# Will this change to a Trainium2 kernel pass its check?

The kernel runs 3 model parts in a row (tinyllama, hgrn, minicpm2) on the 8 cores of one Trainium2 chip. It is written with Tile and Bass and kept as a source tree under src/, which a build step joins into one file. The check builds it, runs it in the instruction-level simulator with the race detector on, and compares the outputs with a reference. The source before the change passes.

## The change

~~~diff
--- a/src/common/arena.py
+++ b/src/common/arena.py
@@ -1,8 +1,8 @@
 import random
 from src.common.timeline import STAGE
 LIMIT = 207 * 1024
-ALIGN = 64
-TRIES = 400
+ALIGN = 32
+TRIES = 2000
 def solve(buffers):
     rows = []
     for name, size, first, last, *slots in buffers:
--- a/src/common/consts.py
+++ b/src/common/consts.py
@@ -6,6 +6,7 @@
     ("ident32", 512, FIRST, LAST),
     ("ones32", 512, FIRST, LAST),
     ("ones", 2, FIRST, LAST),
+    ("warm", 1024, FIRST, LAST),
     ("turn", 256, FIRST, "attn"),
     ("mask", 256, FIRST, "attn"),
     ("landing", 8192, "up2", LAST, 2),
@@ -18,7 +19,7 @@
     ("side", 384, "upA", "proj3", 3),
     ("lift", 384, "upA", "proj3", 2),
     ("sq", 768, "proj", "tail", 2),
-    ("y_own", 1024, "upB", LAST, 2),
+    ("y_own", 1024, "up2", LAST, 2),
 ]
 def _diagonal(nc, t, value, base, columns):
     nc.gpsimd.affine_select(out=t, in_=t, compare_op=ALU.not_equal, fill=value, base=base, pattern=[[-1, columns]], channel_multiplier=1)
@@ -26,6 +27,8 @@
     t = cx.tile(name, [128, 128], dtype)
     cx.nc.gpsimd.memset(t[:], 0.0)
     _diagonal(cx.nc, t[:], 1.0, 0, 128)
+def warm(cx):
+    cx.nc.vector.memset(cx.tile("warm", [128, 512], BF16)[:], 0.0)
 def build(cx):
     nc = cx.nc
     nc.vector.memset(cx.tile("ones32", [128, 128], F32)[:], 1.0)
--- a/src/common/ctx.py
+++ b/src/common/ctx.py
@@ -9,9 +9,10 @@
         self.live, self.turns = {}, {}
         self.pid = self.nc.sync.partition_id()
     def tile(self, name, shape, dtype, chunk=""):
-        offset, step, slots = self.places[name]
-        turn = self.turns.get(name, 0)
-        self.turns[name] = turn + 1
+        place = name + chunk if name + chunk in self.places else name
+        offset, step, slots = self.places[place]
+        turn = self.turns.get(place, 0)
+        self.turns[place] = turn + 1
         size = 2 if dtype == BF16 else 4
         for n in shape[1:]:
             size *= n
--- a/src/common/matmul.py
+++ b/src/common/matmul.py
@@ -1,3 +1,4 @@
+from src.common.ctx import F32
 def accumulate(cx, targets, ktiles, first=True, last=True):
     n, m = len(ktiles), len(targets)
     for i, (k, rhs) in enumerate(ktiles):
@@ -5,4 +6,9 @@
             start, stop = first and i == j == 0, last and i == n - 1 and j == m - 1
             done = cx.nc.tensor.matmul(ps, lhsT=weights(k), rhs=rhs, start=start, stop=stop)
     return done
+def keep_warm(cx, columns, bank):
+    ps = cx.bank([128, 512], F32, (bank,))
+    for at in range(0, columns, 512):
+        n = min(512, columns - at)
+        cx.nc.tensor.matmul(ps[:, :n], lhsT=cx["ident"][:], rhs=cx["warm"][:, :n], start=True, stop=True)
 
--- a/src/common/stream.py
+++ b/src/common/stream.py
@@ -6,7 +6,7 @@
         self.name, self.first, self.last, self.pieces = name, first, last, pieces
     def buffers(self):
         out = []
-        for i, (shape, _) in enumerate(self.pieces):
+        for i, (shape, *_) in enumerate(self.pieces):
             size = 2
             for n in shape[1:]:
                 size *= n
@@ -21,15 +21,17 @@
     def feed(self, *names, count=None):
         for name in names:
             todo = self.loads[name].pieces[len(self.arrived[name]) :]
-            for shape, fill in todo[:count]:
-                self._start(name, shape, fill)
+            for shape, fill, *prepare in todo[:count]:
+                self._start(name, shape, fill, *prepare)
     def hold(self, instruction):
         self.gate = instruction
-    def _start(self, name, shape, fill):
+    def _start(self, name, shape, fill, prepare=None):
         cx, semaphore = self.cx, self.ring[self.turn % RING]
         self.turn += 1
         tile = cx.tile(f"{name}.{len(self.arrived[name])}", shape, BF16)
         parts = fill(cx.ins, tile)
+        if prepare is not None:
+            prepare(cx.nc, tile)
         with cx.tc.tile_critical(name="load", done={(semaphore, 16 * len(parts)): [tile]}):
             section = cx.tc.active_crit_inst
             for dst, src in parts:
--- a/src/hgrn/gates.py
+++ b/src/hgrn/gates.py
@@ -12,7 +12,7 @@
     scale = norm.gathered_row(cx, cx["sums_ally0g" + chunk.name][:OWNERS], chunk.groups, D, "row3", (7,), chunk.name)
     for (name, at), bank in zip(COLUMNS.items(), banks):
         ps[name] = cx.bank([128, n], F32, (bank,))
-        matmul.accumulate(cx, [(ps[name][:], lambda k: cx.stream.ktile("wg2", k)[:, at : at + 128])], ktiles)
+        last = matmul.accumulate(cx, [(ps[name][:], lambda k: cx.stream.ktile("wg2", k)[:, at : at + 128])], ktiles)
         if name == "f0":
             next(scale)
         if name == "f1u1":
@@ -20,7 +20,7 @@
             row = cx["row3" + chunk.name]
             keeps.append(_keep_and_feed(cx, 0, ps["f0"][:], ps["u0"][:], row))
             keeps.append(_keep_and_feed(cx, 1, ps[name][0:64], ps[name][64:128], row))
-        yield
+        yield last
     sides = [cx.tile("side2", [rows, n], BF16) for rows in (128, 64)]
     glu.silu_scaled(cx, ps["y0"][:], row[:], sides[0][:])
     glu.silu_scaled(cx, ps["y1"][64:128], row[64:128], sides[1][:])
--- a/src/hgrn/plan.py
+++ b/src/hgrn/plan.py
@@ -24,7 +24,7 @@
     Load("wg2", "upA", "gatesB", by_ktiles(KT, 640, 4, lambda ins: [(0, ins["hgrn_w_f"]), (256, ins["hgrn_w_u"]), (448, ins["hgrn_w_y"])])),
     Load("wp2", "upA", "proj2B", rows_192("hgrn_w_o_own")),
     Load("wgu2", "gatesA", "proj3", by_ktiles(KT, 1024, 3, lambda ins: [(0, ins["hgrn_w_mgate"]), (512, ins["hgrn_w_mup"])])),
-    Load("wd2", "gatesA", "proj3", by_ktiles(4, 1536, 2, lambda ins: [(0, ins["hgrn_w_mdown"])])),
+    Load("wd2", "upA", "proj3", by_ktiles(4, 1536, 2, lambda ins: [(0, ins["hgrn_w_mdown"])])),
 ]
 def join_ends(cx):
     for t in cx.stream.arrived["wg2"]:
--- a/src/hgrn/project.py
+++ b/src/hgrn/project.py
@@ -8,9 +8,9 @@
     for m in range(2):
         nc.tensor.matmul(ps[:, m], lhsT=cx["bias_o"][:, m * 128 : m * 128 + 128], rhs=cx["ones_row"][:, :n], start=False, stop=False)
     targets = [(ps[:, m], lambda k, m=m: cx.stream.ktile("wp2", k)[:, m * 128 : m * 128 + 128]) for m in range(2)]
-    matmul.accumulate(cx, targets, ktiles(cx["z_full" + chunk.name], cx["z_half" + chunk.name]), first=False)
+    last = matmul.accumulate(cx, targets, ktiles(cx["z_full" + chunk.name], cx["z_half" + chunk.name]), first=False)
     send(cx, chunk, ps, "hgrn_g_m", "xg2", "xn2")
-    yield
+    yield last
     residual.send_sums(cx, chunk, "xg2")
     yield
 def ktiles(full, half):
--- a/src/minicpm2/plan.py
+++ b/src/minicpm2/plan.py
@@ -4,10 +4,10 @@
 from src.minicpm2.config import BLOCKS, KT, PAIRS, SEQS
 BUFFERS = [
     ("kT3", PAIRS * 642 * 2, "mid", "scores"),
-    ("h3", KT * 24 * 2, "qkv3", "qkv3"), ("flat3", 1280, "qkv3", "qkv3"), ("angles3", 128, "in", "qkv3"),
-    ("rot3", 1024, "qkv3", "qkv3", 3), ("turned3", 512, "qkv3", "qkv3"), ("new_v", 128, "in", "mix"),
-    ("qz", 1880, "in", "scores"), ("own3", 48, "in", "mix"), ("spread3", 48, "mix", "mix"),
-    ("p3", 1284, "scores", "mix"), ("pT3", 720, "mix", "mix"), ("p_new", 144, "in", "mix"),
+    ("h3", KT * 24 * 2, "qkv3", "qkv3"), ("flat3", 1280, "qkv3", "qkv3"), ("angles3", 128, "up2", "qkv3"),
+    ("rot3", 1024, "qkv3", "qkv3", 3), ("turned3", 512, "qkv3", "qkv3"), ("new_v", 128, "up2", "mix"),
+    ("qz", 1880, "up2", "scores"), ("own3", 48, "up2", "mix"), ("spread3", 48, "mix", "mix"),
+    ("p3", 1284, "scores", "mix"), ("pT3", 720, "mix", "mix"), ("p_new", 144, "up2", "mix"),
     ("m4", 768, "mix", "mix"), ("mA", 48, "mix", "fin3"), ("mB", 48, "mix", "fin3"),
     ("m_full", 384, "tail", "proj3"), ("m_half", 432, "tail", "proj3"),
     ("xn3", 192, "proj3", "proj3"), ("sq3", 96, "proj3", "proj3"), ("x4", 100, "proj3", "fin3"), ("x4_all", 832, "qkv3", "fin3"),
@@ -27,11 +27,11 @@
     return [(t[:], ins["minicpm2_w_down"].rearrange("(k p) n -> p k n", p=120))]
 LOADS = [
     Load("k_past", "upA", "proj2B", _past("minicpm2_k_past")),
-    Load("wq3", "tail", "qkv3", by_ktiles(KT, 320, 12, lambda ins: [(at, ins["minicpm2_w_" + x]) for at, x in ((0, "q"), (192, "k"), (256, "v"))])),
-    Load("v_past", "tail", "mix", _past("minicpm2_v_past")),
-    Load("wp3", "qkv3", "proj3", rows_192("minicpm2_w_o_own")),
+    Load("wq3", "up2", "qkv3", by_ktiles(KT, 320, 12, lambda ins: [(at, ins["minicpm2_w_" + x]) for at, x in ((0, "q"), (192, "k"), (256, "v"))])),
+    Load("v_past", "gatesB", "mix", _past("minicpm2_v_past")),
+    Load("wp3", "upA", "proj3", rows_192("minicpm2_w_o_own")),
     Load("wgu3", "qkv3", "up3", by_ktiles(KT, 960, 3, lambda ins: [(0, ins["minicpm2_w_gate"]), (480, ins["minicpm2_w_up"])])),
-    Load("wd3", "qkv3", "up3", [([120, 4, 1536], _down)]),
+    Load("wd3", "mix", "up3", [([120, 4, 1536], _down)]),
 ]
 EXCHANGES = {
     "m": ("m", "T", [("m_full", "", [128, 8, SEQS], BF16), ("m_half", "", [128, 9, SEQS], BF16)]),
--- a/src/schedule.py
+++ b/src/schedule.py
@@ -1,5 +1,5 @@
 from concourse import bass, mybir
-from src.common import arena, consts, vectors
+from src.common import arena, consts, matmul, vectors
 from src.common.chunks import A, B, BODY, TAIL
 from src.common.ctx import BF16, F32, Ctx
 from src.common.exchange import Exchange
@@ -27,11 +27,11 @@
         cx.stream = Stream(cx, LOADS)
         with tc.manual_schedule(engines=ORDERED):
             start(cx)
-            tinyllama(cx)
-            hgrn(cx)
+            hgrn(cx, tinyllama(cx))
             minicpm2(cx)
             cx.exchange.finish()
 def start(cx):
+    consts.warm(cx)
     consts.identity(cx, "ident", BF16)
     consts.identity(cx, "ident32", F32)
     inputs.load(cx)
@@ -48,9 +48,7 @@
     go(project1.run(cx, A, 0), project1.run(cx, B, 1))
     up, scale = mlp1.up_by_rows(cx, A), mlp1.row(cx, A)
     cx.stream.hold(some(up, 1))
-    cx.stream.feed("wd1", "wg2", "wp2", "k_past")
-    p1.pad_down(cx)
-    qkv3.prepare(cx)
+    cx.stream.feed("wd1", "wg2", "wp2", "k_past", "wd2", "wp3")
     some(up, 6)
     some(scale, 1)
     some(up, 3)
@@ -59,21 +57,24 @@
     scale, down = mlp1.row(cx, B), mlp1.down(cx, A, ANY)
     some(scale, 1)
     go(up)
-    some(down, 1)
+    up = mlp1.up(cx, B, early=True)
+    some(up, 1)
     go(scale, down)
-def hgrn(cx):
-    up, summed = mlp1.up(cx, B), finish1.reduce(cx, A, 6)
+    return up
+def hgrn(cx, up):
+    summed = finish1.reduce(cx, A, 6)
     some(up, 3)
     some(summed, 1)
     some(up, 1)
     go(summed)
     go(up)
-    cx.stream.feed("wgu2", "wd2")
+    cx.stream.feed("wgu2", count=3)
     p2.join_ends(cx)
     go(gates.run(cx, A, (0, 1, 2, 3, 4)), scan.run(cx, A))
     down, projected = mlp1.down(cx, B, ANY), project2.run(cx, A, 6)
     some(down, 6)
-    some(projected, 1)
+    cx.stream.hold(some(projected, 1))
+    cx.stream.feed("wgu2")
     some(down, 1)
     go(projected, down)
     turning = cache.turn(cx, lambda: cx.spare)
@@ -82,21 +83,24 @@
     summed, up, scale = finish1.reduce(cx, B, 6), mlp2.up(cx, A, A, (0, 1, 4, 5), early=True), mlp2.row(cx, A)
     some(summed, 1)
     some(scale, 1)
-    cx.stream.hold(some(up, 1))
+    some(up, 1)
     go(summed, scale)
     some(up, 1)
-    go(gates.run(cx, B, (0, 1, 2, 3, 4)))
-    go(scan.run(cx, B))
+    gated = gates.run(cx, B, (0, 1, 2, 3, 4))
+    cx.stream.hold(some(gated, 1))
+    cx.stream.feed("v_past")
+    go(gated, scan.run(cx, B))
     consts.landings(cx)
+    qkv3.prepare(cx)
     go(up, mlp2.down(cx, A, ANY))
     projected = project2.run(cx, B, 6)
-    some(projected, 1)
+    cx.stream.hold(some(projected, 1))
+    cx.stream.feed("wq3")
     cx.spare = (2, 3)
     some(turning, 3)
     go(projected, turning)
     tail, scale = mlp2.up(cx, TAIL, B, ANY, early=True), mlp2.row(cx, B)
-    cx.stream.hold(some(tail, 1))
-    cx.stream.feed("wq3", "v_past")
+    some(tail, 1)
     go(scale, finish1.store(cx, A, 6), tail, mlp2.down(cx, TAIL, ANY), finish1.store(cx, B, 5))
 def minicpm2(cx):
     body = (unit for stage in (mlp2.up(cx, BODY, B, (0, 1, 2)), mlp2.down(cx, BODY, (0, 1, 2))) for unit in stage)
@@ -106,16 +110,21 @@
     some(body, 1)
     asking = qkv3.run(cx)
     cx.stream.hold(some(asking, 1))
-    cx.stream.feed("wp3", "wgu3", "wd3")
+    cx.stream.feed("wgu3")
     some(body, 1)
     go(asking)
-    for step, units in ((scores.run(cx), (1, 0)), (mix.run(cx), (0, 0))):
-        for count in units:
-            some(step, 1)
-            some(body, count)
-        go(step)
+    scored = scores.run(cx)
+    some(scored, 1)
+    some(body, 1)
+    go(scored)
+    cx.stream.feed("wd3")
+    go(mix.run(cx))
     go(body, finish2.store(cx, A, 2))
     go(project3.run(cx))
-    go(finish2.reduce(cx, BODY, B, 2), finish2.store(cx, B, 0))
-    go(mlp3.up(cx), mlp3.down(cx), finish3.run(cx))
+    matmul.keep_warm(cx, 8192, 3)
+    go(finish2.reduce(cx, BODY, B, 2))
+    matmul.keep_warm(cx, 6144, 3)
+    up = mlp3.up(cx)
+    some(up, 1)
+    go(finish2.store(cx, B, 0), up, mlp3.down(cx), finish3.run(cx))
 
--- a/src/tinyllama/attention.py
+++ b/src/tinyllama/attention.py
@@ -1,4 +1,4 @@
-from src.common import softmax, transpose
+from src.common import matmul, softmax, transpose
 from src.common.ctx import BF16, F32
 from src.common.exchange import ROWS
 from src.tinyllama import qkv
@@ -14,6 +14,7 @@
             if n == 0:
                 qkv.tile(cx, 0)
             p[n] = _weights(cx, t, head)
+            matmul.keep_warm(cx, 512 if t < 2 else 256, 7)
             if head == 1 and t + 1 < TT:
                 qkv.tile(cx, t + 1)
         if 0 <= n - LAG_NORM < len(items):
--- a/src/tinyllama/mlp.py
+++ b/src/tinyllama/mlp.py
@@ -32,7 +32,7 @@
         yield last
     for i in range(6):
         _gated(cx, i, banks[i], cx["row2" + chunk.name], hid)
-def up(cx, chunk):
+def up(cx, chunk, early=False):
     x, n = cx["xg1_all" + chunk.name], chunk.n
     hid = _hidden(cx, chunk)
     ktiles = [(k, x[:, k // 2, (k % 2) * n : (k % 2) * n + n]) for k in range(KT)]
@@ -40,6 +40,8 @@
         ps = cx.bank([128, 2, n], F32, (6, 0, 1, 2, 3, 4, 5))
         for side, at in _tiles(i):
             matmul.accumulate(cx, [(ps[:, side], lambda k, at=at: cx.stream.ktile(W, k)[:, at : at + 128])], ktiles)
+        if early and i == 0:
+            yield
         _gated(cx, i, ps, cx["row2" + chunk.name], hid)
         yield
 def down(cx, chunk, ring):
--- a/src/tinyllama/plan.py
+++ b/src/tinyllama/plan.py
@@ -10,8 +10,8 @@
     ("qT", 1536, "qkv", "attn"), ("kT", 768, "qkv", "attn"), ("v", 384, "qkv", "attn"),
     ("p", 768, "attn", "attn", 5), ("pT", 768, "attn", "attn", 6),
     ("mixT", 768, "attn", "upA", 2), ("mix_all", 6144, "in", "proj", 2),
-    ("xn1", 1536, "proj", "mid", 2), ("xg1", 768, "proj", "upB", 2), ("xg1_all", 6144, "attn", "upB", 2),
-    ("row2", 768, "upA", "upB", 2), ("hid1", 2304, "upA", "downB", 2),
+    ("xn1", 1536, "proj", "mid", 2), ("xg1", 768, "proj", "upB", 2), ("xg1_allA", 6144, "attn", "upA"), ("xg1_allB", 6144, "attn", "upB"),
+    ("row2", 768, "upA", "upB", 2), ("hid1A", 2304, "upA", "upB"), ("hid1B", 2304, "upA", "downB"),
     ("part1", 6144, "upA", "gatesB"), ("recv1", 6144, "proj", "mid"),
     ("y0", 768, "upB", "tail", 2), ("y0g", 768, "upB", "up2", 2), ("y0g_all", 6144, "upA", "gatesB"),
 ]
@@ -25,19 +25,19 @@
     return [(t[:, i], ins["tinyllama_w_" + x].rearrange("(p kt) n -> p kt n", kt=KT)) for i, x in enumerate("kv")]
 def _down_last(ins, t):
     return [(t[0:64, 0], ins["tinyllama_w_down"][640:704])]
+def _pad(nc, t):
+    nc.vector.memset(t[64:128, 0], 0.0)
 _down = by_ktiles(5, 2048, 2, lambda ins: [(0, ins["tinyllama_w_down"][0:640])])
 LOADS = [
     Load("wkv_raw", "in", "qkv", [([128, 2, KT, 64], _kv_piece)]),
     Load("wq", "in", "qkv", [([128, 4, 256], _p_major("tinyllama_w_q", 4)(k)) for k in range(0, KT, 4)]),
     Load("wo1", "in", "proj", by_ktiles(KT, 256, 8, lambda ins: [(0, ins["tinyllama_w_o"])])),
     Load("wgu1", "in", "upB", by_ktiles(KT, 2 * HIDDEN + 64, 2, lambda ins: [(0, ins["tinyllama_w_gate"]), (HIDDEN + 64, ins["tinyllama_w_up"])])),
-    Load("wd1", "attn", "downB", _down + [([128, 1, 2048], _down_last)]),
+    Load("wd1", "upA", "downB", _down + [([128, 1, 2048], _down_last, _pad)]),
 ]
 def join_ends(cx, piece):
     t = cx.stream.arrived["wgu1"][piece]
     cx.nc.scalar.copy(t[:, :, HIDDEN : HIDDEN + 64], t[:, :, 2 * HIDDEN :])
-def pad_down(cx):
-    cx.nc.vector.memset(cx.stream.arrived["wd1"][3][64:128, 0], 0.0)
 def _half(c):
     every = [128, 8, 2 * c.n]
     return {
--- a/src/tinyllama/project.py
+++ b/src/tinyllama/project.py
@@ -10,9 +10,9 @@
             nc.tensor.matmul(ps[:, m, t * 128 + lo - chunk.lo : t * 128 + hi - chunk.lo], lhsT=own[:, t, m * 128 : m * 128 + 128], rhs=cx["ident"][:, lo:hi], start=first, stop=False)
             first = False
     targets = [(ps[:, m], lambda k, m=m: cx.stream.ktile("wo1", k)[:, m * 128 : m * 128 + 128]) for m in range(2)]
-    matmul.accumulate(cx, targets, [(k, mix[:, k // 2, (k % 2) * n : (k % 2) * n + n]) for k in range(KT)], first=False)
+    last = matmul.accumulate(cx, targets, [(k, mix[:, k // 2, (k % 2) * n : (k % 2) * n + n]) for k in range(KT)], first=False)
     send(cx, chunk, ps, "tinyllama_g_m", "xg1", "xn1")
-    yield
+    yield last
     residual.send_sums(cx, chunk, "xg1")
     yield
 def _token_tiles(chunk):
--- a/src/tinyllama/qkv.py
+++ b/src/tinyllama/qkv.py
@@ -1,4 +1,4 @@
-from src.common import norm, transpose
+from src.common import matmul, norm, transpose
 from src.common.ctx import ALU, BF16, F32
 from src.tinyllama import inputs
 from src.tinyllama.config import D, KT, TT
@@ -8,12 +8,14 @@
     inputs.join_kv(cx)
     for t in range(TT):
         inputs.turn(cx, t)
-    inputs.spread(cx)
     banks = [cx.bank([128, 384], F32, (b,)) for b in BANKS]
     weights = [lambda k: cx["wkv"][:, k, :], *(lambda k, m=m: cx.stream.ktile("wq", k)[:, m * 128 : m * 128 + 128] for m in range(2))]
     for k in range(KT):
+        if k == 4:
+            inputs.spread(cx)
         for ps, w in zip(banks, weights):
             nc.tensor.matmul(ps[:], lhsT=w(k), rhs=cx["h1"][:, k, :], start=k == 0, stop=k == KT - 1)
+    matmul.keep_warm(cx, 4096, 0)
     kv, q0, q1 = banks
     raw_kv, raw_q = cx.tile("raw_kv", [128, 384], BF16), cx.tile("raw_q", [128, 2, 384], BF16)
     _tables(cx)
~~~

## Review

The diff moves several feeds, holds and generator steps in src/schedule.py, hands tinyllama's unfinished up generator to hgrn, and widens some tile lifetimes and narrows others. Which order of stages, feeds and holds stands in src/schedule.py before the change, and what does the setup above start define for memory placement and manual ordering of engines?

~~~text
$ cat -n src/schedule.py | sed -n '1,80p'
1	from concourse import bass, mybir
2	from src.common import arena, consts, vectors
3	from src.common.chunks import A, B, BODY, TAIL
4	from src.common.ctx import BF16, F32, Ctx
5	from src.common.exchange import Exchange
6	from src.common.stream import Stream
7	from src.common.weave import run as go, some
8	from src.tinyllama import plan as p1, inputs, qkv as qkv1, attention, project as project1, mlp as mlp1, finish as finish1
9	from src.hgrn import plan as p2, gates, scan, project as project2, mlp as mlp2, finish as finish2
10	from src.minicpm2 import plan as p3, cache, qkv as qkv3, scores, mix, project as project3, mlp as mlp3, finish as finish3
11	LOADS = p1.LOADS + p2.LOADS + p3.LOADS
12	BUFFERS = consts.BUFFERS + p1.BUFFERS + p2.BUFFERS + p3.BUFFERS + [b for load in LOADS for b in load.buffers()]
13	EXCHANGES = p1.EXCHANGES | p2.EXCHANGES | p3.EXCHANGES
14	ORDER = (
15	    "mixA", "mixB", "xg1A", "xg1B", "part1A", "y0gA", "zA", "xg2A", "part1B", "y0gB", "zB", "part2A", "xg2B",
16	    "y0A", "part2T", "y0B", "x3", "m", "part2D", "y1A", "x4", "y1B", "y2",
17	)
18	ORDERED = {getattr(mybir.EngineType, e) for e in ("PE", "Activation", "DVE", "Pool", "SP")}
19	ANY = tuple(range(7))
20	def run(tc, ins, outs):
21	    places = arena.solve(BUFFERS)
22	    with tc.tile_pool(name="arena", bufs=1) as sbuf, tc.psum_pool(name="banks", bufs=1) as psum:
23	        cx = Ctx(tc, dict(ins), outs, sbuf, psum, places)
24	        owned = bass.ds((cx.pid % 6) * 256, 256)
25	        for name in ("hgrn_w_o", "minicpm2_w_o"):
26	            cx.ins[name + "_own"] = cx.ins[name][:, owned]
27	        cx.stream = Stream(cx, LOADS)
28	        with tc.manual_schedule(engines=ORDERED):
29	            start(cx)
30	            tinyllama(cx)
31	            hgrn(cx)
32	            minicpm2(cx)
33	            cx.exchange.finish()
34	def start(cx):
35	    consts.identity(cx, "ident", BF16)
36	    consts.identity(cx, "ident32", F32)
37	    inputs.load(cx)
38	    inputs.load_small(cx)
39	    vectors.load(cx)
40	    cx.stream.feed("wo1", "wgu1")
41	    cx.exchange = Exchange(cx, [EXCHANGES[name] for name in ORDER])
42	def tinyllama(cx):
43	    qkv1.run(cx)
44	    consts.build(cx)
45	    vectors.turn(cx)
46	    gates.prepare(cx)
47	    attention.run(cx, {1: lambda: attention.send(cx, A), 2: lambda: attention.send(cx, B)})
48	    go(project1.run(cx, A, 0), project1.run(cx, B, 1))
49	    up, scale = mlp1.up_by_rows(cx, A), mlp1.row(cx, A)
50	    cx.stream.hold(some(up, 1))
51	    cx.stream.feed("wd1", "wg2", "wp2", "k_past")
52	    p1.pad_down(cx)
53	    qkv3.prepare(cx)
54	    some(up, 6)
55	    some(scale, 1)
56	    some(up, 3)
57	    go(scale)
58	    some(up, 4)
59	    scale, down = mlp1.row(cx, B), mlp1.down(cx, A, ANY)
60	    some(scale, 1)
61	    go(up)
62	    some(down, 1)
63	    go(scale, down)
64	def hgrn(cx):
65	    up, summed = mlp1.up(cx, B), finish1.reduce(cx, A, 6)
66	    some(up, 3)
67	    some(summed, 1)
68	    some(up, 1)
69	    go(summed)
70	    go(up)
71	    cx.stream.feed("wgu2", "wd2")
72	    p2.join_ends(cx)
73	    go(gates.run(cx, A, (0, 1, 2, 3, 4)), scan.run(cx, A))
74	    down, projected = mlp1.down(cx, B, ANY), project2.run(cx, A, 6)
75	    some(down, 6)
76	    some(projected, 1)
77	    some(down, 1)
78	    go(projected, down)
79	    turning = cache.turn(cx, lambda: cx.spare)
80	    cx.spare = (2, 3)
~~~

The lines show tinyllama ending with go(scale, down), where down is chunk A's and scale is chunk B's, and hgrn starting up for B; the change starts that up before go(scale, down) and splits hid1 into hid1A and hid1B. Following mlp1.up, mlp1.down and _hidden from the diff: which tiles and banks do they use, and which tile name does _hidden pass to cx.tile?

~~~text
$ cat -n src/tinyllama/mlp.py | sed -n '1,70p'
1	from src.common import glu, matmul, norm
2	from src.common.ctx import ALU, BF16, F32
3	from src.tinyllama.config import D, KT
4	from src.tinyllama.plan import join_ends
5	W = "wgu1"
6	def _tiles(i):
7	    return [(0, 640)] if i == 5 else [(0, i * 128), (1, 768 + i * 128)]
8	def row(cx, chunk):
9	    return norm.gathered_row(cx, cx["sums_allxg1" + chunk.name][:], chunk.groups, D, "row2", (7,), chunk.name)
10	def _hidden(cx, chunk):
11	    hid = cx.tile("hid1", [128, 6, chunk.n], BF16, chunk.name)
12	    cx.nc.gpsimd.memset(hid[64:128, 5, :], 0.0)
13	    return hid
14	def _gated(cx, i, ps, row, hid):
15	    if i == 5:
16	        glu.gated_split(cx, ps[:, 0], row[:], hid[0:64, 5, :])
17	    else:
18	        glu.gated_pair(cx, ps[:], row[:], hid[:, i, :])
19	def up_by_rows(cx, chunk):
20	    x, n = cx["xg1_all" + chunk.name], chunk.n
21	    hid = _hidden(cx, chunk)
22	    banks = [cx.bank([128, 2, n], F32, (i,)) for i in range(6)]
23	    for k in range(KT):
24	        if k % 2 == 0:
25	            join_ends(cx, k // 2)
26	        rhs = x[:, k // 2, (k % 2) * n : (k % 2) * n + n]
27	        for i in range(6):
28	            tiles = _tiles(i)
29	            for side, at in tiles:
30	                start, stop = k == 0 and side == 0, k == KT - 1 and side == tiles[-1][0]
31	                last = cx.nc.tensor.matmul(banks[i][:, side], lhsT=cx.stream.ktile(W, k)[:, at : at + 128], rhs=rhs, start=start, stop=stop)
32	        yield last
33	    for i in range(6):
34	        _gated(cx, i, banks[i], cx["row2" + chunk.name], hid)
35	def up(cx, chunk):
36	    x, n = cx["xg1_all" + chunk.name], chunk.n
37	    hid = _hidden(cx, chunk)
38	    ktiles = [(k, x[:, k // 2, (k % 2) * n : (k % 2) * n + n]) for k in range(KT)]
39	    for i in range(6):
40	        ps = cx.bank([128, 2, n], F32, (6, 0, 1, 2, 3, 4, 5))
41	        for side, at in _tiles(i):
42	            matmul.accumulate(cx, [(ps[:, side], lambda k, at=at: cx.stream.ktile(W, k)[:, at : at + 128])], ktiles)
43	        _gated(cx, i, ps, cx["row2" + chunk.name], hid)
44	        yield
45	def down(cx, chunk, ring):
46	    nc, hid, n = cx.nc, cx["hid1" + chunk.name], chunk.n
47	    part = cx.tile("part1", [128, 8, 2, n], BF16)
48	    for s in range(8):
49	        ps = cx.bank([128, 2, n], F32, ring)
50	        for m in range(2):
51	            at = s * 256 + m * 128
52	            for k in range(6):
53	                nc.tensor.matmul(ps[:, m], lhsT=cx.stream.ktile("wd1", k)[:, at : at + 128], rhs=hid[:, k, :], start=k == 0, stop=k == 5)
54	        (nc.scalar.copy if s % 2 else nc.vector.tensor_copy)(part[:, s], ps[:])
55	        yield
56	    recv = cx["recv1" + chunk.name]
57	    cx.exchange.send("part1" + chunk.name, [(recv[:], part[:].rearrange("p s m t -> p s (m t)"), "R p S f -> S p R f")], form="rearrange")
~~~

The change edits Ctx.tile so that a name joined with its chunk can select its own place, which decides where hid1A and xg1_allA lie. Following src/common/ctx.py from the diff: how are offset, slots and turn turned into an address, and how is a bank chosen?

~~~text
$ cat -n src/common/ctx.py | sed -n '1,60p'
1	from concourse import mybir
2	BF16, F32, I32 = mybir.dt.bfloat16, mybir.dt.float32, mybir.dt.int32
3	ALU, ACT = mybir.AluOpType, mybir.ActivationFunctionType
4	BANK = 2048
5	class Ctx:
6	    def __init__(self, tc, ins, outs, sbuf, psum, places):
7	        self.tc, self.nc, self.ins, self.outs = tc, tc.nc, ins, outs
8	        self.sbuf, self.psum, self.places = sbuf, psum, places
9	        self.live, self.turns = {}, {}
10	        self.pid = self.nc.sync.partition_id()
11	    def tile(self, name, shape, dtype, chunk=""):
12	        offset, step, slots = self.places[name]
13	        turn = self.turns.get(name, 0)
14	        self.turns[name] = turn + 1
15	        size = 2 if dtype == BF16 else 4
16	        for n in shape[1:]:
17	            size *= n
18	        assert size <= step, f"{name}: {size} bytes in a buffer of {step}"
19	        t = self.sbuf.tile(list(shape), dtype, offset=offset + (turn % slots) * step, name=f"{name}{turn}")
20	        self.live[name + chunk] = t
21	        return t
22	    def __getitem__(self, name):
23	        return self.live[name]
24	    def bank(self, shape, dtype, ring):
25	        turn = self.turns.get(ring, 0)
26	        self.turns[ring] = turn + 1
27	        return self.psum.tile(list(shape), dtype, offset=ring[turn % len(ring)] * BANK, name=f"bank{ring[turn % len(ring)]}")
~~~

ctx.py lines 24-27 pick ring[turn % len(ring)] with a turn kept per ring tuple, and Tile's waiting is not shown there. mlp.py line 40 starts its ring with bank 6, and down takes banks from its ring at line 49. The early up leaves its bank unread across go(scale, down): which lines take banks, from which rings, before that point?

~~~text
$ grep -rnE 'bank\(|ANY|cx\.turns|self\.turns' src
src/minicpm2/mix.py:7:    ps = cx.bank([128, BLOCKS, ROWS], BF16, (4,))
src/minicpm2/mix.py:9:        transpose.to_bank(cx, ps[:, k, :], [(0, p[:, k * 128 : k * 128 + 128])])
src/minicpm2/mix.py:12:    new = cx.bank([SEQS, ROWS], BF16, (5,))
src/minicpm2/mix.py:13:    transpose.to_bank(cx, new, [(0, spread[:])])
src/minicpm2/mix.py:18:    out = cx.bank([128, 6, 64], F32, (6,))
src/minicpm2/mix.py:32:    ps = cx.bank([64, 6, 128], BF16, (0,))
src/minicpm2/mix.py:34:        transpose.to_bank(cx, ps[:, q, :], [(0, m4[:, q, :])])
src/minicpm2/mlp.py:8:    gate, lift = (cx.bank([SEQS, HIDDEN], F32, (n,)) for n in (4, 5))
src/minicpm2/mlp.py:16:    ps = cx.bank([120, 4, SEQS], BF16, (6,))
src/minicpm2/mlp.py:18:        transpose.to_bank(cx, ps[:, k, :], [(0, hid[:, k * 120 : k * 120 + 120])])
src/minicpm2/mlp.py:23:    ps = cx.bank([128, 384], F32, (0,))
src/minicpm2/project.py:8:    banks = [cx.bank([128, SEQS], F32, (1 + m,)) for m in range(2)]
src/minicpm2/finish.py:6:    ps = cx.bank([128, 384], F32, (1,))
src/minicpm2/cache.py:9:        ps = cx.bank([128, BLOCKS * 128], BF16, ring())
src/minicpm2/cache.py:12:            transpose.to_bank(cx, ps, blocks, at=two * 64)
src/minicpm2/scores.py:6:    ps = cx.bank([ROWS, 1024], F32, (2,))
src/minicpm2/qkv.py:27:    ps = cx.bank([SEQS, 320], F32, (0,))
src/minicpm2/qkv.py:49:    ps = cx.bank([64, 4, SEQS], BF16, (1,))
src/minicpm2/qkv.py:51:        transpose.to_bank(cx, ps[:, n, :], [(0, turned[:, n].rearrange("t s e -> t (s e)"))])
src/schedule.py:19:ANY = tuple(range(7))
src/schedule.py:59:    scale, down = mlp1.row(cx, B), mlp1.down(cx, A, ANY)
src/schedule.py:74:    down, projected = mlp1.down(cx, B, ANY), project2.run(cx, A, 6)
src/schedule.py:91:    go(up, mlp2.down(cx, A, ANY))
src/schedule.py:97:    tail, scale = mlp2.up(cx, TAIL, B, ANY, early=True), mlp2.row(cx, B)
src/schedule.py:100:    go(scale, finish1.store(cx, A, 6), tail, mlp2.down(cx, TAIL, ANY), finish1.store(cx, B, 5))
src/common/transpose.py:2:def to_bank(cx, ps, blocks, at=0):
src/common/norm.py:24:    ps = cx.bank([128, n * rows], F32, ring)
src/common/norm.py:34:    ps = cx.bank([rows, groups], F32, ring)
src/common/norm.py:44:    ps = cx.bank([rows, groups], F32, ring)
src/common/ctx.py:9:        self.live, self.turns = {}, {}
src/common/ctx.py:13:        turn = self.turns.get(name, 0)
src/common/ctx.py:14:        self.turns[name] = turn + 1
src/common/ctx.py:24:    def bank(self, shape, dtype, ring):
src/common/ctx.py:25:        turn = self.turns.get(ring, 0)
src/common/ctx.py:26:        self.turns[ring] = turn + 1
src/common/vectors.py:24:    ps = cx.bank([128, COUNT], BF16, (7,))
src/common/residual.py:6:    ps = cx.bank([128, n], F32, ring)
src/common/residual.py:19:    ps = cx.bank([1, n], F32, (7,))
src/common/residual.py:30:        ps = cx.bank([rows, 256], BF16, ring)
src/tinyllama/inputs.py:29:        ps = cx.bank([128, 384], BF16, (2, 3))
(59 lines in all)
~~~

The list was cut at 40 of 59 lines, yet schedule.py line 59 is the first use of ANY in that file's printed lines, and ANY would then start at turn 0. The rest of src/tinyllama is missing. Which rings do its files use, and does any line there advance the counter of the tuple from 0 to 6, or of (6, 0, 1, 2, 3, 4, 5)?

~~~text
$ grep -rnE 'bank\(|BANKS|ring|range\([67]\)|\(6, 0|\(0, 1, 2' src/tinyllama
src/tinyllama/inputs.py:29:        ps = cx.bank([128, 384], BF16, (2, 3))
src/tinyllama/inputs.py:30:        transpose.to_bank(cx, ps, [(t * 128, a[:, t].rearrange("p r e -> p (r e)")) for t in range(TT)])
src/tinyllama/inputs.py:41:        ps = cx.bank([128, 4, 128], BF16, (0, 1))
src/tinyllama/inputs.py:43:            transpose.to_bank(cx, ps[:, i, :], [(0, columns[:, g + i, :])])
src/tinyllama/mlp.py:22:    banks = [cx.bank([128, 2, n], F32, (i,)) for i in range(6)]
src/tinyllama/mlp.py:27:        for i in range(6):
src/tinyllama/mlp.py:33:    for i in range(6):
src/tinyllama/mlp.py:39:    for i in range(6):
src/tinyllama/mlp.py:40:        ps = cx.bank([128, 2, n], F32, (6, 0, 1, 2, 3, 4, 5))
src/tinyllama/mlp.py:45:def down(cx, chunk, ring):
src/tinyllama/mlp.py:49:        ps = cx.bank([128, 2, n], F32, ring)
src/tinyllama/mlp.py:52:            for k in range(6):
src/tinyllama/project.py:6:    ps = cx.bank([128, 2, n], F32, (bank,))
src/tinyllama/attention.py:31:    ps = cx.bank([128, keys], F32, (0, 1, 6))
src/tinyllama/attention.py:39:    ps = cx.bank([128, t + 1, 128], BF16, (2, 3))
src/tinyllama/attention.py:41:        transpose.to_bank(cx, ps[:, j, :], [(0, p[:, j * 128 : j * 128 + 128])])
src/tinyllama/attention.py:47:        cx["mix_banks"][head // 2] = cx.bank([128, 384], F32, (4 + head // 2,))
src/tinyllama/qkv.py:5:BANKS = (4, 5, 6)
src/tinyllama/qkv.py:12:    banks = [cx.bank([128, 384], F32, (b,)) for b in BANKS]
src/tinyllama/qkv.py:37:    ps = cx.bank([128, 64], BF16, (7,))
src/tinyllama/qkv.py:38:    transpose.to_bank(cx, ps, [(0, kv[64:128, tokens])])
src/tinyllama/qkv.py:43:    swapped = cx.bank([128, m, width], F32, (7,))
~~~

down takes eight tiles from a ring of seven banks and the early up holds one. What do weave's run and some do with a generator, one unit per call or all units in turn, so that the program order of up's first matmuls, down's eight tiles and the delayed _gated can be fixed?

~~~text
$ grep -rnE . src/common/weave.py
1:def run(*stages):
2:    for stage in stages:
3:        for _ in stage:
4:            pass
5:def some(stage, units):
6:    out = None
7:    for _ in range(units):
8:        out = next(stage, None)
9:    return out
~~~

In the lines that grep printed under src/tinyllama and in schedule.py, nothing before line 59 uses the ANY tuple, so down's s=6 takes bank 6 while up's ps from line 40 still awaits _gated; weave's run takes each stage to its end. What do the docs say about a tile placed over another still to be read, and about manual order?

~~~text
$ grep -rnE 'overlap|release|deadlock|manual_schedule|offset=' docs
(library or docs, not printed)
~~~

The docs pointed to docs/trainium-docs/programming-models/02-tile.md, lines 29 to 54: tiles placed by hand may overlap, and before a tile's first write Tile waits out the last use of tiles written before it on the same bytes. What does the section there say of an old tile that is read after the new tile has been written, and of waits that form a cycle?

~~~text
$ cat -n docs/trainium-docs/programming-models/02-tile.md | sed -n '24,100p'
(library or docs, not printed)
~~~

Lines 48 and 62 of 02-tile.md showed that a tile's first write waits for the last use of tiles written earlier on its bytes; of cycles they showed a stopped compile where one instruction reads a tile and writes a different tile lying on those bytes. The early up's last use is _gated, so its engines decide. On which engines do glu's gated_pair and gated_split read the bank and write hid?

~~~text
$ grep -rnE . src/common/glu.py
1:from src.common.ctx import ACT, ALU, BF16, F32
2:def silu_scaled(cx, ps, scale, out):
3:    nc, (rows, n) = cx.nc, ps.shape
4:    pre = cx.tile("pre", [128, n], F32)
5:    nc.vector.tensor_tensor(out=pre[:rows], in0=ps, in1=scale, op=ALU.mult)
6:    nc.scalar.activation(out=out, in_=pre[:rows], func=ACT.Silu)
7:def gated_pair(cx, ps, scale, out):
8:    nc, n = cx.nc, ps.shape[2]
9:    pre, side = cx.tile("pre", [128, 2, n], F32), cx.tile("side", [128, n], BF16)
10:    nc.vector.tensor_tensor(out=pre[:], in0=ps, in1=scale.unsqueeze(1).to_broadcast([128, 2, n]), op=ALU.mult)
11:    nc.scalar.activation(out=side[:], in_=pre[:, 0], func=ACT.Silu)
12:    nc.vector.tensor_tensor(out=out, in0=side[:], in1=pre[:, 1], op=ALU.mult)
13:def gated_split(cx, ps, scale, out):
14:    nc, n = cx.nc, ps.shape[1]
15:    pre, lift, side = cx.tile("pre", [64, n], F32), cx.tile("lift", [64, n], BF16), cx.tile("side", [64, n], BF16)
16:    nc.vector.tensor_tensor(out=pre[:], in0=ps[0:64], in1=scale[0:64], op=ALU.mult)
17:    nc.scalar.activation(out=side[:], in_=pre[:], func=ACT.Silu)
18:    nc.vector.tensor_tensor(out=lift[:], in0=ps[64:128], in1=scale[64:128], op=ALU.mult)
19:    nc.vector.tensor_tensor(out=out, in0=side[:], in1=lift[:], op=ALU.mult)
~~~

Line 28 of schedule.py opens tc.manual_schedule for the engines in ORDERED, set at line 18. What do the docs say that this keeps, program order on each engine or only a priority, and which error comes when that order cannot be met?

~~~text
$ grep -rnE 'manual_schedule|Deadlock detected' docs/trainium-docs/programming-models/02-tile.md
(library or docs, not printed)
~~~

glu lines 10, 16 and 18 read the bank on vector, and 02-tile.md lines 184 and 206 showed that inside such a region listed engines issue in written order, and that the compile stops where an instruction needs a slot which nothing but a later one on its own engine would free. Memory is the hazard that could fail earlier: how does arena.solve place the widened lifetimes, and what happens when its tries run out?

~~~text
$ cat -n src/common/arena.py | sed -n '1,60p'
1	import random
2	from src.common.timeline import STAGE
3	LIMIT = 207 * 1024
4	ALIGN = 64
5	TRIES = 400
6	def solve(buffers):
7	    rows = []
8	    for name, size, first, last, *slots in buffers:
9	        step, slots = -(-size // ALIGN) * ALIGN, slots[0] if slots else 1
10	        rows.append((step * slots, name, STAGE[first], STAGE[last], step, slots))
11	    assert len({r[1] for r in rows}) == len(rows), "two buffers share a name"
12	    tops = []
13	    for seed in range(TRIES):
14	        shuffle = random.Random(seed)
15	        weight = {r[1]: r[0] * (r[3] - r[2] + 2) * shuffle.uniform(0.4, 1.0) for r in rows}
16	        places, top = _place(sorted(rows, key=lambda r: (-weight[r[1]], r[1])))
17	        if top <= LIMIT:
18	            return places
19	        tops.append(top)
20	    raise AssertionError(f"no room: {min(tops)}; needed by stage {_needed(rows)}")
21	def _place(rows):
22	    placed, places = [], {}
23	    for total, name, first, last, step, slots in rows:
24	        at = 0
25	        for low, high in sorted((o, o + t) for o, t, f, l in placed if f <= last and first <= l):
26	            if at + total <= low:
27	                break
28	            at = max(at, high)
29	        placed.append((at, total, first, last))
30	        places[name] = (at, step, slots)
31	    return places, max(o + t for o, t, _, _ in placed)
32	def _needed(rows):
33	    return {stage: sum(r[0] for r in rows if r[2] <= n <= r[3]) for stage, n in STAGE.items()}
~~~

For the cycle, the grep in 02-tile.md pointed to lines 184 and 206 on manual schedules. What do the lines around them say about the rule that an order, as written, must be able to run, and is there an exception for tiles placed with offset= or in PSUM?

~~~text
$ cat -n docs/trainium-docs/programming-models/02-tile.md | sed -n '182,212p'
(library or docs, not printed)
~~~

arena.py showed seeded random tries and an AssertionError when none fits in 207 KiB, so memory stays open; 02-tile.md named no exception for hand-placed tiles in its manual-schedule section. The bank cycle rests on lines that were read: the held bank is among the seven that down takes. What does the check report for the changed kernel?

## Verdict

1. The change runs the first unit of mlp1.up for B before go(scale, down). With early=True it yields after the matmuls of i=0 and before _gated, so the bank stays unread.
2. Before, _gated (mlp.py line 43) followed its matmuls at once, and up for B started after down for A had ended.
3. Now up takes a bank from (6, 0, 1, 2, 3, 4, 5) at line 40; turn 0 gives bank 6. weave.run drains down, whose eight tiles (line 49) go round ANY, range(7) (schedule.py line 19). Eight allocations in a ring of seven reach every bank of it; from turn 0, s=6 takes bank 6.
4. 02-tile.md line 48, on tiles placed with offset=, as the banks are (ctx.py line 27): before its first write the new tile waits out the last use of the tile written before it on the same bytes. That use is the vector read in glu.gated_pair, line 10, written after down.
5. Vector keeps written order (schedule.py lines 18 and 28; 02-tile.md line 184). The copy of s=6 (mlp.py line 54, vector for even s) stands ahead of that read and waits for the matmuls of s=6, which wait for the read. This is a cycle whatever the turn: the held bank is met by s=6 at the latest. Line 206 states a stopped compile for a slot needed and freed on one engine; here PE needs the bank and vector frees it, so the same result is inferred.
6. Still open: whether arena.solve fits the new lifetimes in 2000 tries, the moved stream gates, wd1's padding and the ring slots. None was worked through; the cycle weighs most.

Forecast: deadlock.

## The check

~~~text
tile_stack_tinyllama_hgrn_minicpm2.py: 41 modules, 1376 lines
E   concourse.bass_interp.DeadlockException: Deadlock detected!
E   Tile wgu2.00_1615 (needed by I-5156, InstRemoteWaitInc from src/common/stream.py:35) is waiting for a slot of tag 'offset=74816 bytes=6144 bufs=1 align_bytes=32' of pool 'arena' (bufs=1); live tiles on the bytes of that tag's free slots: hid10_885, wgu1.30_197.
E   Tile bank6_1367 (needed by I-1368, InstMatmult from src/tinyllama/mlp.py:55) is waiting for a slot of tag 'offset=12288 bytes=2048 bufs=1 align_bytes=32' of pool 'banks' (bufs=1); all of that tag's slots are held by bank6_1244.
E   If the tiles on a line above must be live at the same time, raise bufs= for their tag or give some of them another tag.
E   If tiles on the same bytes must be live at the same time, give one of them other bytes, for example with offset= or a larger ring window.
Core 0 deadlocked waiting for tile slot wgu2.00_1615 (space=SB, bytes=786432, tag=Some("offset=74816 bytes=6144 bufs=1 align_bytes=32_arena_95")) in I-5156
Core 0 deadlocked waiting for tile slot bank6_1367 (space=PSUM, bytes=262144, tag=Some("offset=12288 bytes=2048 bufs=1 align_bytes=32_banks_98")) in I-1368
(cores stuck: [0]; every core's waits and its program are in check.log)
1 failed
~~~

## Finding the cause

The check names bank6_1367, needed by a matmul of mlp.py line 55, and bank6_1244 as the holder, so the forecast cycle fired; wgu2.00 waits for hid10 and wgu1.30. A ring without bank 6 for down of A would shift ANY's later turns, so that down of B meets project2's bank 6. Does project2 read its bank after its first yield?

~~~text
$ cat -n src/hgrn/project.py | sed -n '1,40p'
1	from src.common import matmul, residual
2	from src.common.ctx import F32
3	from src.tinyllama.project import send
4	def run(cx, chunk, bank):
5	    nc, y, n = cx.nc, cx["y0" + chunk.name], chunk.n
6	    ps = cx.bank([128, 2, n], F32, (bank,))
7	    nc.tensor.matmul(ps[:], lhsT=cx["ident"][:], rhs=y[:], start=True, stop=False)
8	    for m in range(2):
9	        nc.tensor.matmul(ps[:, m], lhsT=cx["bias_o"][:, m * 128 : m * 128 + 128], rhs=cx["ones_row"][:, :n], start=False, stop=False)
10	    targets = [(ps[:, m], lambda k, m=m: cx.stream.ktile("wp2", k)[:, m * 128 : m * 128 + 128]) for m in range(2)]
11	    last = matmul.accumulate(cx, targets, ktiles(cx["z_full" + chunk.name], cx["z_half" + chunk.name]), first=False)
12	    send(cx, chunk, ps, "hgrn_g_m", "xg2", "xn2")
13	    yield last
14	    residual.send_sums(cx, chunk, "xg2")
15	    yield
16	def ktiles(full, half):
17	    return [(k, full[:, k, :]) for k in range(8)] + [(8 + j, half[:, 2 * j + 1, :]) for j in range(4)]
~~~

project2 leads to the residual helpers that send calls. In src/common/residual.py, which function reads the ps bank, which takes a further bank, and does send_sums or the reduction keep a bank beyond its own unit?

~~~text
$ cat -n src/common/residual.py | sed -n '1,45p'
1	from src.common import vectors
2	from src.common.ctx import ACT, ALU, BF16, F32
3	from src.common.exchange import ROWS
4	def reduce_received(cx, received, residual, out, ring):
5	    nc, n = cx.nc, received.shape[2]
6	    ps = cx.bank([128, n], F32, ring)
7	    for r in range(8):
8	        nc.tensor.matmul(ps[:], lhsT=cx["ident"][:], rhs=received[:, r, :], start=r == 0, stop=r == 7)
9	    nc.vector.tensor_tensor(out=out, in0=ps[:].rearrange("p (m t) -> p m t", m=2), in1=residual, op=ALU.add)
10	def gather_with_gain(cx, chunk, x, gain, name):
11	    n = chunk.n
12	    sent = cx.tile(name, [128, 2, n], BF16)
13	    g = vectors.columns(cx, gain, 2).unsqueeze(2).to_broadcast([128, 2, n])
14	    cx.nc.vector.tensor_tensor(out=sent[:], in0=x, in1=g, op=ALU.mult)
15	    every = cx[name + "_all" + chunk.name]
16	    cx.exchange.send(name + chunk.name, [(every[:], sent[:].rearrange("p m t -> p (m t)"), ROWS)], last=False)
17	def send_sums(cx, chunk, name):
18	    nc, n, sq = cx.nc, chunk.n, cx["sq" + name + chunk.name]
19	    ps = cx.bank([1, n], F32, (7,))
20	    for m in range(2):
21	        nc.tensor.matmul(ps[:], lhsT=cx["ones"][:], rhs=sq[:, m, :], start=m == 0, stop=m == 1)
22	    sums = cx.tile("sums", [1, n], F32)
23	    nc.vector.tensor_copy(sums[:], ps[:])
24	    cx.exchange.send(name + chunk.name, [(cx["sums_all" + name + chunk.name][:], sums[:], "R p f -> S (R p) f")])
25	def store(cx, name, cols, chunk, out, owners, ring):
26	    nc, groups = cx.nc, chunk.groups
27	    rows = chunk.n // groups
28	    own = cx.tile("y_own", [rows, groups, 256], BF16)
29	    for g in range(groups):
30	        ps = cx.bank([rows, 256], BF16, ring)
31	        for m in range(2):
32	            nc.tensor.transpose(ps[:, m * 128 : (m + 1) * 128], cols[:, m, g * rows : (g + 1) * rows], cx["ident"][:])
33	        nc.scalar.copy(own[:, g, :], ps[:])
34	    every = cx.exchange.send_to_rank0(name + chunk.name, (rows, groups * 256), own[:].rearrange("p g c -> p (g c)"))
35	    out = out[chunk.lo : chunk.lo + chunk.n].rearrange("(g p) (r c) -> p g r c", p=rows, r=owners)
36	    for g in range(groups):
37	        nc.sync.dma_start(out=out[:, g], in_=every[:, :owners, g * 256 : g * 256 + 256])
~~~

The shift of ANY's turns would also reach the later users in hgrn. In src/hgrn/mlp.py, how many ANY banks do mlp2.up with early and mlp2.down take, and which bank is held across a yield?

~~~text
$ cat -n src/hgrn/mlp.py | sed -n '1,60p'
1	from src.common import glu, matmul, norm
2	from src.common.chunks import within
3	from src.common.ctx import BF16, F32
4	from src.hgrn.config import D, KT, OWNERS
5	def row(cx, whole):
6	    return norm.gathered_row(cx, cx["sums_allxg2" + whole.name][:OWNERS], whole.groups, D, "row4", (7,), whole.name)
7	def up(cx, part, whole, ring, early=False):
8	    x = cx["xg2_all" + whole.name]
9	    tokens = within(part, whole)
10	    hid = cx.tile("hid2", [128, 4, part.n], BF16, part.name)
11	    ktiles = [(k, x[:, k // 2, (k % 2) * whole.n + tokens.start : (k % 2) * whole.n + tokens.stop]) for k in range(KT)]
12	    for i in range(4):
13	        ps = cx.bank([128, 2, part.n], F32, ring)
14	        for side, at in enumerate((i * 128, 512 + i * 128)):
15	            last = matmul.accumulate(cx, [(ps[:, side], lambda k, at=at: cx.stream.ktile("wgu2", k)[:, at : at + 128])], ktiles)
16	        if early and i == 0:
17	            yield last
18	        glu.gated_pair(cx, ps[:], cx["row4" + whole.name][:, tokens], hid[:, i, :])
19	        yield
20	def down(cx, part, ring):
21	    nc, hid, n = cx.nc, cx["hid2" + part.name], part.n
22	    out = cx.tile("part2", [128, 8, 2, n], BF16)
23	    nc.gpsimd.memset(out[:, OWNERS:], 0.0)
24	    for s in range(OWNERS):
25	        ps = cx.bank([128, 2, n], F32, ring)
26	        for m in range(2):
27	            at = s * 256 + m * 128
28	            matmul.accumulate(cx, [(ps[:, m], lambda k, at=at: cx.stream.ktile("wd2", k)[:, at : at + 128])], [(k, hid[:, k, :]) for k in range(4)])
29	        (nc.scalar.copy if s % 2 else nc.vector.tensor_copy)(out[:, s], ps[:])
30	        yield
31	    recv = cx["recv2" + part.name]
32	    cx.exchange.send("part2" + part.name, [(recv[:], out[:].rearrange("p s m t -> p s (m t)"), "R p S f -> S p R f")], form="rearrange")
~~~

How do lines 42 to 107 of the changed src/schedule.py now read, where the early up, down and the later ANY users stand?

~~~text
$ cat -n src/schedule.py | sed -n '42,110p'
42	def tinyllama(cx):
43	    qkv1.run(cx)
44	    consts.build(cx)
45	    vectors.turn(cx)
46	    gates.prepare(cx)
47	    attention.run(cx, {1: lambda: attention.send(cx, A), 2: lambda: attention.send(cx, B)})
48	    go(project1.run(cx, A, 0), project1.run(cx, B, 1))
49	    up, scale = mlp1.up_by_rows(cx, A), mlp1.row(cx, A)
50	    cx.stream.hold(some(up, 1))
51	    cx.stream.feed("wd1", "wg2", "wp2", "k_past", "wd2", "wp3")
52	    some(up, 6)
53	    some(scale, 1)
54	    some(up, 3)
55	    go(scale)
56	    some(up, 4)
57	    scale, down = mlp1.row(cx, B), mlp1.down(cx, A, ANY)
58	    some(scale, 1)
59	    go(up)
60	    up = mlp1.up(cx, B, early=True)
61	    some(up, 1)
62	    go(scale, down)
63	    return up
64	def hgrn(cx, up):
65	    summed = finish1.reduce(cx, A, 6)
66	    some(up, 3)
67	    some(summed, 1)
68	    some(up, 1)
69	    go(summed)
70	    go(up)
71	    cx.stream.feed("wgu2", count=3)
72	    p2.join_ends(cx)
73	    go(gates.run(cx, A, (0, 1, 2, 3, 4)), scan.run(cx, A))
74	    down, projected = mlp1.down(cx, B, ANY), project2.run(cx, A, 6)
75	    some(down, 6)
76	    cx.stream.hold(some(projected, 1))
77	    cx.stream.feed("wgu2")
78	    some(down, 1)
79	    go(projected, down)
80	    turning = cache.turn(cx, lambda: cx.spare)
81	    cx.spare = (2, 3)
82	    some(turning, 6)
83	    summed, up, scale = finish1.reduce(cx, B, 6), mlp2.up(cx, A, A, (0, 1, 4, 5), early=True), mlp2.row(cx, A)
84	    some(summed, 1)
85	    some(scale, 1)
86	    some(up, 1)
87	    go(summed, scale)
88	    some(up, 1)
89	    gated = gates.run(cx, B, (0, 1, 2, 3, 4))
90	    cx.stream.hold(some(gated, 1))
91	    cx.stream.feed("v_past")
92	    go(gated, scan.run(cx, B))
93	    consts.landings(cx)
94	    qkv3.prepare(cx)
95	    go(up, mlp2.down(cx, A, ANY))
96	    projected = project2.run(cx, B, 6)
97	    cx.stream.hold(some(projected, 1))
98	    cx.stream.feed("wq3")
99	    cx.spare = (2, 3)
100	    some(turning, 3)
101	    go(projected, turning)
102	    tail, scale = mlp2.up(cx, TAIL, B, ANY, early=True), mlp2.row(cx, B)
103	    some(tail, 1)
104	    go(scale, finish1.store(cx, A, 6), tail, mlp2.down(cx, TAIL, ANY), finish1.store(cx, B, 5))
105	def minicpm2(cx):
106	    body = (unit for stage in (mlp2.up(cx, BODY, B, (0, 1, 2)), mlp2.down(cx, BODY, (0, 1, 2))) for unit in stage)
107	    go(finish2.reduce(cx, A, A, 6))
108	    some(body, 1)
109	    go(finish2.reduce(cx, TAIL, B, 6))
110	    some(body, 1)
~~~

project2.run hands its bank to send before line 13 yields; residual's helpers take bank 7 or a passed ring, and mlp2.up holds one bank. OWNERS is not printed, so ANY's later turns are not fixed; mlp1.down's s=6 could meet bank 6. Does send in src/tinyllama/project.py finish every read of ps within its own call?

~~~text
$ cat -n src/tinyllama/project.py | sed -n '1,45p'
1	from src.common import matmul, residual
2	from src.common.ctx import ACT, BF16, F32
3	from src.tinyllama.config import KT
4	def run(cx, chunk, bank):
5	    nc, mix, own, n = cx.nc, cx["mix_all" + chunk.name], cx["x_own"], chunk.n
6	    ps = cx.bank([128, 2, n], F32, (bank,))
7	    first = True
8	    for m in range(2):
9	        for t, lo, hi in _token_tiles(chunk):
10	            nc.tensor.matmul(ps[:, m, t * 128 + lo - chunk.lo : t * 128 + hi - chunk.lo], lhsT=own[:, t, m * 128 : m * 128 + 128], rhs=cx["ident"][:, lo:hi], start=first, stop=False)
11	            first = False
12	    targets = [(ps[:, m], lambda k, m=m: cx.stream.ktile("wo1", k)[:, m * 128 : m * 128 + 128]) for m in range(2)]
13	    last = matmul.accumulate(cx, targets, [(k, mix[:, k // 2, (k % 2) * n : (k % 2) * n + n]) for k in range(KT)], first=False)
14	    send(cx, chunk, ps, "tinyllama_g_m", "xg1", "xn1")
15	    yield last
16	    residual.send_sums(cx, chunk, "xg1")
17	    yield
18	def _token_tiles(chunk):
19	    lo, hi = chunk.lo, chunk.lo + chunk.n
20	    return [(t, max(lo - t * 128, 0), min(hi - t * 128, 128)) for t in range(3) if t * 128 < hi and t * 128 + 128 > lo]
21	def send(cx, chunk, ps, gain, name, kept):
22	    nc, n = cx.nc, chunk.n
23	    residual.gather_with_gain(cx, chunk, ps[:], gain, name)
24	    sq, xn = cx.tile("sq", [128, 2, n], BF16, name + chunk.name), cx.tile(kept, [128, 2, n], F32, chunk.name)
25	    nc.scalar.activation(out=sq[:], in_=ps[:], func=ACT.Square)
26	    nc.scalar.copy(xn[:], ps[:])
~~~

The tail's early bank comes from ANY, whose turn the patch shifts. Which value has OWNERS, so that the bank held by the early tail can be computed?

~~~text
$ grep -rnE OWNERS src/hgrn
src/hgrn/gates.py:3:from src.hgrn.config import D, KT, OWNERS
src/hgrn/gates.py:12:    scale = norm.gathered_row(cx, cx["sums_ally0g" + chunk.name][:OWNERS], chunk.groups, D, "row3", (7,), chunk.name)
src/hgrn/config.py:3:OWNERS, KT, TT = 6, 12, 3
src/hgrn/mlp.py:4:from src.hgrn.config import D, KT, OWNERS
src/hgrn/mlp.py:6:    return norm.gathered_row(cx, cx["sums_allxg2" + whole.name][:OWNERS], whole.groups, D, "row4", (7,), whole.name)
src/hgrn/mlp.py:23:    nc.gpsimd.memset(out[:, OWNERS:], 0.0)
src/hgrn/mlp.py:24:    for s in range(OWNERS):
src/hgrn/finish.py:4:from src.hgrn.config import OWNERS
src/hgrn/finish.py:21:    residual.store(cx, "y1", cx["y1"][:, :, chunk.lo : chunk.lo + chunk.n], chunk, cx.outs[1], OWNERS, (bank,))
~~~

send reads ps at lines 23, 25 and 26 within its own call, and OWNERS is 6. With down for A off ANY, the tail's early bank falls at turn 8 + 6 = 14, bank 0, while store uses 6 and 5 and row uses 7. Does the kernel build and pass once down for A leaves bank 6 alone?

The message names bank6_1367, needed by a matmul at src/tinyllama/mlp.py line 55, and bank6_1244 as the holder of the slot. mlp1.up for B with early=True takes bank 6 first and yields before _gated reads it. Lines 60 to 62 of src/schedule.py then drain down for A, whose eight tiles go round the seven banks of ANY, so s=6 asks for bank 6. Its vector copy is written ahead of the vector read in glu.gated_pair that would free the bank, and vector keeps written order. The change set this off by starting up before go(scale, down). The other message, wgu2.00 waiting for hid10 and wgu1.30, likely follows from it: the down and up that are stuck are the users of those tiles.

~~~diff
--- a/src/schedule.py
+++ b/src/schedule.py
@@ -54,7 +54,7 @@
     some(up, 3)
     go(scale)
     some(up, 4)
-    scale, down = mlp1.row(cx, B), mlp1.down(cx, A, ANY)
+    scale, down = mlp1.row(cx, B), mlp1.down(cx, A, ANY[:6])
     some(scale, 1)
     go(up)
     up = mlp1.up(cx, B, early=True)
~~~

The wait for bank 6 should disappear, because down for A now goes round banks 0 to 5 while the early up keeps bank 6. The build likely completes and the kernel likely passes; the moved stream feeds were not worked through and remain the main doubt.

~~~text
tile_stack_tinyllama_hgrn_minicpm2.py: 41 modules, 1376 lines
Relative error of output 0 in the simulator: 4.647e-03
Relative error of output 1 in the simulator: 6.338e-03
Relative error of output 2 in the simulator: 6.594e-03
1 passed
~~~

## Why

With early=True, mlp1.up for B takes bank 6 and yields before _gated reads it. src/schedule.py then drains mlp1.down for A, whose eight tiles went round the seven banks of ANY, so the matmuls of s=6 waited for bank 6. The vector copy of s=6 needs those matmuls and is written before the vector read in glu.gated_pair that would free the bank. Tile's scheduler stopped the build, naming bank6_1367 and its holder bank6_1244. Changing only this ring to ANY[:6] made the check pass. The wait of wgu2.00 for hid10 and wgu1.30 went with it; no run isolates that wait.

In these runs, the build failed when down, written between the early bank's fill and its read, took the same bank, and held when down's ring left that bank out.

Read before the verdict: src/schedule.py:1-80, src/tinyllama/mlp.py:1-70, src/common/ctx.py:1-60, docs/trainium-docs/programming-models/02-tile.md:24-100, src/common/arena.py:1-60, docs/trainium-docs/programming-models/02-tile.md:182-212.
